# Will this change to a Trainium2 kernel pass its check?

The kernel runs 3 model parts in a row (persimmon, moonl, qwen317) on the 8 cores of one Trainium2 chip. It is written with Tile and Bass and kept as a source tree under src/, which a build step joins into one file. The check builds it, runs it in the instruction-level simulator with the race detector on, and compares the outputs with a reference. The source before the change passes.

## The change

~~~diff
--- a/src/common/places.py
+++ b/src/common/places.py
@@ -19,9 +19,9 @@
     "w_o": (16, *(W + 24 + 16 * a for a in range(4))),
     "w_up": (16, *(W + 88.5 + 16 * m for m in range(2))),
     "w_down": (8, W, W + 8, W + 16, W + 120.5),
-    "h": (24, A), "b_qkv": (1.5, A + 59.5), "bias": (1.5, W + 124.5), "moments": (1 / 32, W + 126), "first_moments": (1 / 32, W + 126.125), "all_moments": (1 / 16, W + 126.25), "b_col": (1, W + 126.5),
+    "h": (24, A), "b_qkv": (1.5, A + 59.5), "bias": (1.5, W + 124.5), "moments": (1 / 32, A + 56.5), "first_moments": (1 / 32, A + 56.625), "all_moments": (1 / 16, A + 56.75), "b_col": (1, A + 57),
     "x": (4, *(W + 88.5 + 4 * i for i in range(6))), "n1": (4, *(W + 112.5 + 4 * i for i in range(3))),
-    "qkT": (6, A + 24), "v": (3, A + 30), "sq": (2, A + 33, A + 35), "qn": (2, A + 37, A + 39), "turned": (1, A + 41, A + 42),
+    "qT": (6, A + 24), "kT": (3, W + 126.5), "v": (3, A + 30), "sq": (2, A + 33, A + 35), "qn": (2, A + 37, A + 39), "turned": (1, A + 41, A + 42),
     "tmp": (2, A + 43, A + 45), "p": (1.5, A + 47, A + 48.5, A + 50), "pT": (1.5, A + 51.5, A + 53, A + 54.5),
     "one": (1 / 32, *(A + 56 + i / 32 for i in range(16))), "mix_out": (3, A + 56.5), "mix_in": (3, A + 59.5),
     "cs": (0.5, A + 33), "gains": (0.5, A + 35),
@@ -44,7 +44,7 @@
 }
 QWEN = {
     "k_past": (4, W + 106.5, W + 110.5, W + 84, A + 10), "v_past": (16, W),
-    "kT": (8, W + 16, A + 24), "q_w_qkv": (16, W + 60), "q_w_o": (8, W + 76),
+    "q_kT": (8, W + 16, A + 24), "q_w_qkv": (16, W + 60), "q_w_o": (8, W + 76),
     "q_sums": (1 / 32, A + 61), "q_sq": (1, A + 22.5), "q_n": (4, W + 119), "q_hT_own": (0.5, W + 123), "q_hT": (4, W + 24),
     "q_h": (4, W + 31), "q_part": (1, W + 35), "q_arrived": (8, W + 36), "q_y2": (1, W + 44), "q_one": (0.125, W + 45),
     "q_qk": (1, W + 45.125), "q_u": (1, W + 46.125), "q_t": (1, W + 47.125), "q_sq2": (1, W + 48.125), "q_qkv": (0.75, W + 49.125),
--- a/src/persimmon/attention.py
+++ b/src/persimmon/attention.py
@@ -3,16 +3,14 @@
 from src.common.arena import Banks
 from src.common.types import BF, CORES, F32, P
 from src.persimmon import config as c
-from src.persimmon import heads, ln1, qkv
+from src.persimmon import heads, ln1, loads, qkv
 BEHIND, AHEAD = 2, 2
 def scores(ctx, plan, i, h, ring):
     nc, n = ctx.nc, 128 * (i + 1)
-    pair, lo = h // 2, 64 * (h % 2)
-    q = plan.qkT[lo : lo + 64, pair, 128 * i : 128 * i + 128]
     s = ring.next([P, max(n, 512)], F32)
     for a in range(0, n, 512):
         b = min(a + 512, n)
-        nc.tensor.matmul(s[:, a:b], q, plan.qkT[lo : lo + 64, c.PAIRS + pair, a:b], start=True, stop=b < n)
+        nc.tensor.matmul(s[:, a:b], plan.qT[:, h, 128 * i : 128 * i + 128], plan.kT[:, h // 2, a:b], start=True, stop=b < n)
     nc.tensor.matmul(s[:, n - 128 : n], ctx.const.ident[:], ctx.const.mask[:], start=False, stop=True)
     return s
 def turn_p(ctx, i, p, ps_t):
@@ -26,7 +24,8 @@
         ctx.nc.tensor.matmul(out[lo : lo + 64, :], plan.v[:, k, 64 * h : 64 * h + 64], pT[:, k, :], start=k == 0, stop=k == i)
 def run(ctx, plan, begin_next):
     nc = ctx.nc
-    plan.qkT = ctx.tile("qkT", [P, 2 * c.PAIRS, c.TOKENS], BF)
+    plan.qT, plan.kT = ctx.tile("qT", [P, c.MY_HEADS, c.TOKENS], BF), ctx.tile("kT", [P, c.PAIRS, c.TOKENS], BF)
+    nc.vector.memset(plan.qT[:], 0.0)
     plan.v = ctx.tile("v", [P, c.TILES, c.MY_COLS], BF)
     plan.send = ctx.tile("mix_out", [P, CORES, c.PAIRS, c.TILES, 16], BF)
     plan.h = ctx.tile("h", [P, c.KT, c.TOKENS], BF)
@@ -54,6 +53,8 @@
             ln1.transpose(ctx, plan, 0, normed[0], half, early, on)
         ln1.share_moments(ctx, plan)
         order.behind(ctx, ctx.const.widen_first(), plan.own_moments, "DVE takes the moments ahead of the vectors")
+        ctx.stream.hold(plan.moments_arrived)
+        loads.o(ctx, plan)
         qkv.bias_rows(ctx, plan, Banks(ctx, "bias", [6, 7]))
         qkv.scale_weights(ctx, plan)
         for i in range(AHEAD):
--- a/src/persimmon/ln1.py
+++ b/src/persimmon/ln1.py
@@ -12,7 +12,7 @@
     own = ctx.tile("moments", [c.MY_TOKENS, 2], F32)
     plan.own_moments = moments(ctx, plan.x, own)
     plan.moments = ctx.tile("all_moments", [P, c.TILES, 2], F32)
-    exchange.gather(ctx, "moments", plan.moments[:], own[:], "R (i j) f -> S (R j) i f", j=OWN)
+    plan.moments_arrived = exchange.gather(ctx, "moments", plan.moments[:], own[:], "R (i j) f -> S (R j) i f", j=OWN)
 def rows(ctx, plan, i):
     n = ctx.tile("n1", [P, c.WIDTH], BF)
     if i == 0:
--- a/src/persimmon/qkv.py
+++ b/src/persimmon/qkv.py
@@ -31,7 +31,10 @@
         if n % 2:
             nc.tensor.matmul(out[:], self.ctx.const.ones[:], plan.bias[:, lo:hi, :], start=False, stop=True)
 def transpose(ctx, plan, i, rows, ps_t):
-    ps = ps_t.next([P, 4, P], BF)
+    ps, cols = ps_t.next([P, 4, P], BF), slice(128 * i, 128 * i + 128)
     turn.blocks(ctx, ps, rows, 0, 4)
-    evac.copy(ctx, plan.qkT[:, :, 128 * i : 128 * i + 128], ps[:], on="act")
+    evac.copy(ctx, plan.kT[:, :, cols], ps[:, 2:4, :], on="act")
+    for par, on in enumerate(("act", "dve")):
+        half = slice(64 * par, 64 * par + 64)
+        evac.copy(ctx, plan.qT[half, par::2, cols], ps[half, 0:2, :], on=on)
 
--- a/src/qwen317/loads.py
+++ b/src/qwen317/loads.py
@@ -22,7 +22,7 @@
     return k_past
 def turn_keys(ctx, plan, quarter, k_past, ring):
     if quarter == 0:
-        plan.kT = [ctx.tile("kT", [P, 8, c.PAST], BF) for _ in range(2)]
+        plan.kT = [ctx.tile("q_kT", [P, 8, c.PAST], BF) for _ in range(2)]
     for b in range(0, 4, 2):
         ps = ring.next([P, 2, c.PAST], BF)
         for a in range(2):
--- a/src/schedule.py
+++ b/src/schedule.py
@@ -26,7 +26,6 @@
     loads.own_rows(ctx, plan)
     loads.biases(ctx, plan)
     ctx.const.rest(ctx)
-    loads.o(ctx, plan)
     attention.run(ctx, plan, oproj.begin(ctx, plan))
     loads.up(ctx, plan)
     loads.down(ctx, plan)
~~~

## Review

The diff moves the moments tiles, splits qkT into qT and kT, and delays loads.o behind a hold. What does src/common/places.py lay over the addresses W + 126 to W + 129.5, A + 24 to A + 30 and A + 56 to A + 60?

~~~text
$ cat -n src/common/places.py | sed -n '1,80p'
1	SBUF_KB = 207.5
2	W, A = 16.5, 145.0
3	def _const(byte, size):
4	    return (size / 1024, byte / 1024)
5	CONST = {
6	    "ident": _const(0, 256), "mask": _const(256, 256), "ones": _const(512, 256), "pick": _const(768, 32),
7	    "vec": _const(800, 480), "eps": (32 / 1024, 1280 / 1024, 1312 / 1024), "own16": _const(1344, 32), "own": _const(1376, 192),
8	    "source": _const(9248, 64), "vec_rows": _const(1632, 256), "vec_raw": _const(1888, 256), "pick_i": _const(2848, 1152),
9	    "stats": (160 / 1024, *((2144 + 160 * i) / 1024 for i in range(4))),
10	    "rows": _const(4000, 4096),
11	    "x_own": _const(8096, 4096),
12	    "q_raw": _const(8096, 1024), "own_row": _const(9120, 64), "head": _const(9184, 32), "head_block": _const(9216, 32),
13	    "table": _const(12192, 3072), "swing": _const(15264, 1536),
14	    "m_turn_k": _const(12192, 512), "m_turn_q": _const(12704, 512), "m_cs": _const(13216, 256),
15	    "q_table": _const(13472, 2048), "of_batch": _const(15520, 1024),
16	}
17	PERSIMMON = {
18	    "w_qkv_in": (24, W + 24), "w_qkv": (24, W),
19	    "w_o": (16, *(W + 24 + 16 * a for a in range(4))),
20	    "w_up": (16, *(W + 88.5 + 16 * m for m in range(2))),
21	    "w_down": (8, W, W + 8, W + 16, W + 120.5),
22	    "h": (24, A), "b_qkv": (1.5, A + 59.5), "bias": (1.5, W + 124.5), "moments": (1 / 32, W + 126), "first_moments": (1 / 32, W + 126.125), "all_moments": (1 / 16, W + 126.25), "b_col": (1, W + 126.5),
23	    "x": (4, *(W + 88.5 + 4 * i for i in range(6))), "n1": (4, *(W + 112.5 + 4 * i for i in range(3))),
24	    "qkT": (6, A + 24), "v": (3, A + 30), "sq": (2, A + 33, A + 35), "qn": (2, A + 37, A + 39), "turned": (1, A + 41, A + 42),
25	    "tmp": (2, A + 43, A + 45), "p": (1.5, A + 47, A + 48.5, A + 50), "pT": (1.5, A + 51.5, A + 53, A + 54.5),
26	    "one": (1 / 32, *(A + 56 + i / 32 for i in range(16))), "mix_out": (3, A + 56.5), "mix_in": (3, A + 59.5),
27	    "cs": (0.5, A + 33), "gains": (0.5, A + 35),
28	    "x1": (8, A + 24), "n2": (4, A + 32), "h2": (3, A + 36), "h2_all": (24, A),
29	    "hid": (12, A + 39), "relu": (1.5, A + 51, A + 52.5, A + 54), "y0": (4, A + 51),
30	    "part": (6, A + 56, A + 32), "arrived": (6, *(A + 6 * a for a in range(4))),
31	}
32	MOONL = {
33	    "m_w_q": (54, W + 24), "m_w_kv": (10.5, W + 78),
34	    "m_w_lift": (18, W + 88.5), "m_w_kT": (9, W + 106.5),
35	    "m_w_o": (12, W, W + 12, A + 39),
36	    "m_w_gu": (24, W + 24), "m_w_down": (12, W + 48),
37	    "m_n1": (3, W + 115.5), "m_h": (2, W + 118.5), "m_lat_own": (1, W + 120.5), "m_lat": (5, A), "m_latT": (5, A + 5),
38	    "m_qT": (2, A + 10), "m_rot": (1.5, A + 12), "m_t1": (3, A + 13.5), "m_t2": (3, W + 121.5), "m_rotT": (1, W + 124.5),
39	    "m_qL": (5.75, A + 32), "m_p": (1.25, A + 56, A + 57.25, A + 58.5), "m_pT": (2, A + 18, A + 20), "m_mixL": (5.75, A + 24),
40	    "m_mixT": (2, A + 30), "m_one": (1 / 32, *(A + 55 + i / 32 for i in range(16))), "m_sq": (1, A + 38),
41	    "m_x3": (6, A + 32), "m_n3": (3, A + 39), "m_h3": (2, A + 42), "m_h3_all": (15, W + 88.5),
42	    "m_hid": (5, A + 44), "m_th": (1.25, A + 10, A + 11.25), "m_gate": (1.25, A + 12.5, A + 13.75),
43	    "m_part": (3, A + 55, A + 58), "m_arrived": (3, A, A + 3, A + 6, A + 16, A + 19), "m_y1": (3, W + 116),
44	}
45	QWEN = {
46	    "k_past": (4, W + 106.5, W + 110.5, W + 84, A + 10), "v_past": (16, W),
47	    "kT": (8, W + 16, A + 24), "q_w_qkv": (16, W + 60), "q_w_o": (8, W + 76),
48	    "q_sums": (1 / 32, A + 61), "q_sq": (1, A + 22.5), "q_n": (4, W + 119), "q_hT_own": (0.5, W + 123), "q_hT": (4, W + 24),
49	    "q_h": (4, W + 31), "q_part": (1, W + 35), "q_arrived": (8, W + 36), "q_y2": (1, W + 44), "q_one": (0.125, W + 45),
50	    "q_qk": (1, W + 45.125), "q_u": (1, W + 46.125), "q_t": (1, W + 47.125), "q_sq2": (1, W + 48.125), "q_qkv": (0.75, W + 49.125),
51	    "q_qm": (1, W + 50), "q_p": (1, W + 51), "q_pT": (1, W + 52), "q_dot": (0.5, W + 53), "q_fresh": (0.0625, W + 53.5),
52	    "q_mix": (0.125, W + 53.625),
53	}
54	PLACES = CONST | PERSIMMON | MOONL | QWEN
~~~

Lines 2, 18 to 26 show W + 128.5 equals A; kT (3 KB) ends at W + 129.5, so it crosses the first KB of h. The moments tiles and b_col lie inside mix_out. Hazards: these two overlaps, and the late w_o load. In which order does attention.py allocate and use them?

~~~text
$ cat -n src/persimmon/attention.py | sed -n '1,80p'
1	from concourse import mybir
2	from src.common import evac, order, softmax, turn
3	from src.common.arena import Banks
4	from src.common.types import BF, CORES, F32, P
5	from src.persimmon import config as c
6	from src.persimmon import heads, ln1, qkv
7	BEHIND, AHEAD = 2, 2
8	def scores(ctx, plan, i, h, ring):
9	    nc, n = ctx.nc, 128 * (i + 1)
10	    pair, lo = h // 2, 64 * (h % 2)
11	    q = plan.qkT[lo : lo + 64, pair, 128 * i : 128 * i + 128]
12	    s = ring.next([P, max(n, 512)], F32)
13	    for a in range(0, n, 512):
14	        b = min(a + 512, n)
15	        nc.tensor.matmul(s[:, a:b], q, plan.qkT[lo : lo + 64, c.PAIRS + pair, a:b], start=True, stop=b < n)
16	    nc.tensor.matmul(s[:, n - 128 : n], ctx.const.ident[:], ctx.const.mask[:], start=False, stop=True)
17	    return s
18	def turn_p(ctx, i, p, ps_t):
19	    ps, pT = ps_t.next([P, c.TILES, P], BF), ctx.tile("pT", [P, c.TILES, P], BF)
20	    turn.blocks(ctx, ps, p, 0, i + 1)
21	    evac.copy(ctx, pT[:, : i + 1, :], ps[:, : i + 1, :], on="act")
22	    return pT
23	def mix(ctx, plan, i, h, pT, out):
24	    lo = 64 * (h % 2)
25	    for k in range(i + 1):
26	        ctx.nc.tensor.matmul(out[lo : lo + 64, :], plan.v[:, k, 64 * h : 64 * h + 64], pT[:, k, :], start=k == 0, stop=k == i)
27	def run(ctx, plan, begin_next):
28	    nc = ctx.nc
29	    plan.qkT = ctx.tile("qkT", [P, 2 * c.PAIRS, c.TOKENS], BF)
30	    plan.v = ctx.tile("v", [P, c.TILES, c.MY_COLS], BF)
31	    plan.send = ctx.tile("mix_out", [P, CORES, c.PAIRS, c.TILES, 16], BF)
32	    plan.h = ctx.tile("h", [P, c.KT, c.TOKENS], BF)
33	    ps_qk, ps_v, ps_t, ps_m = (Banks(ctx, name, [bank]) for name, bank in (("qk", 0), ("v", 1), ("turn", 6), ("mix", 7)))
34	    one_bank, two_banks, ps_ln = Banks(ctx, "s", [2, 3, 4]), Banks(ctx, "s2", [2, 4]), Banks(ctx, "ln1", [5])
35	    early, waiting, turned_p, turned, normed = Banks(ctx, "ln1", [2, 3, 4, 5]), [], [], {}, {}
36	    def turn_next():
37	        i, h, p = waiting.pop(0)
38	        turned_p.append((i, h, turn_p(ctx, i, p, ps_t)))
39	    def mix_next():
40	        i, h, pT = turned_p.pop(0)
41	        if h % 2 == 0:
42	            plan.out = ps_m.next([P, P], F32)
43	        mix(ctx, plan, i, h, pT, plan.out)
44	        if h % 2:
45	            evac.copy(ctx, plan.send[:, :, h // 2, i, :], plan.out[:].rearrange("p (s j) -> p s j", j=16), on="dve")
46	    def after_quarter(project, n):
47	        if n == 1:
48	            turned[project.i] = heads.norm_and_turn(ctx, plan, project.i, project.qk)
49	        if n == 3:
50	            evac.copy(ctx, plan.v[:, project.i, :], project.v[:, 0, :], on="act")
51	    with ctx.tc.manual_schedule(engines={mybir.EngineType.PE}):
52	        normed[0] = ln1.rows(ctx, plan, 0)
53	        for half, on in enumerate(("act", "dve")):
54	            ln1.transpose(ctx, plan, 0, normed[0], half, early, on)
55	        ln1.share_moments(ctx, plan)
56	        order.behind(ctx, ctx.const.widen_first(), plan.own_moments, "DVE takes the moments ahead of the vectors")
57	        qkv.bias_rows(ctx, plan, Banks(ctx, "bias", [6, 7]))
58	        qkv.scale_weights(ctx, plan)
59	        for i in range(AHEAD):
60	            project = qkv.Project(ctx, plan, i, ps_qk, ps_v)
61	            for n in range(4):
62	                project.quarter(n)
63	                if i:
64	                    after_quarter(project, n)
65	            normed[i + 1] = ln1.rows(ctx, plan, i + 1)
66	            if i == 0:
67	                heads.tables(ctx, plan)
68	                for n in range(4):
69	                    after_quarter(project, n)
70	            for half, on in enumerate(("act", "dve")):
71	                ln1.transpose(ctx, plan, i + 1, normed[i + 1], half, early, on)
72	        normed[AHEAD + 1] = ln1.rows(ctx, plan, AHEAD + 1)
73	        for i in range(c.TILES):
74	            qkv.transpose(ctx, plan, i, turned[i], ps_t)
75	            project = qkv.Project(ctx, plan, i + AHEAD, ps_qk, ps_v) if i + AHEAD < c.TILES else None
76	            for h in range(c.MY_HEADS):
77	                n, ahead = 128 * (i + 1), i + AHEAD + 1
78	                s = scores(ctx, plan, i, h, one_bank if n <= 512 else two_banks)
79	                p, one = ctx.tile("p", [P, c.TOKENS], BF), ctx.tile("one", [P, 4], F32)
80	                softmax.rows(ctx, p[:, :n], s[:, :n], one, nc.vector)
~~~

How does src/common/arena.py place a tile, and what does it do when two tiles overlap?

~~~text
$ cat -n src/common/arena.py | sed -n '1,80p'
1	from contextlib import ExitStack
2	from src.common.places import PLACES, SBUF_KB
3	KB = 1024
4	BANK = 2 * KB
5	SIZE = {"bfloat16": 2, "float32": 4}
6	class Arena:
7	    def __init__(self, tc):
8	        self.stack, self.count, self.turns = ExitStack(), 0, {}
9	        self.sb = self.stack.enter_context(tc.sbuf_pool(name="arena", bufs=1))
10	        self.ps = self.stack.enter_context(tc.psum_pool(name="banks", bufs=1))
11	    def _tag(self, name):
12	        self.count += 1
13	        return f"{name}_{self.count}"
14	    def tile(self, name, shape, dtype):
15	        size, *slots = PLACES[name]
16	        turn = self.turns[name] = self.turns.get(name, -1) + 1
17	        offset, need = int(slots[turn % len(slots)] * KB), SIZE[dtype.name]
18	        for n in shape[1:]:
19	            need *= n
20	        assert need <= size * KB and offset + need <= SBUF_KB * KB and offset % 32 == 0, (name, need, size, offset)
21	        return self.sb.tile(shape, dtype, name=name, tag=self._tag(name), offset=offset)
22	    def bank(self, name, shape, dtype, bank):
23	        return self.ps.tile(shape, dtype, name=name, tag=self._tag(name), offset=bank * BANK)
24	    def close(self):
25	        self.stack.close()
26	class Banks:
27	    def __init__(self, ctx, name, banks):
28	        self.mem, self.name, self.banks, self.turn = ctx.mem, name, list(banks), 0
29	    def next(self, shape, dtype):
30	        bank = self.banks[self.turn % len(self.banks)]
31	        self.turn += 1
32	        return self.mem.bank(self.name, shape, dtype, bank)
~~~

arena.py lines 14 to 23 give each tile its own tag at a fixed offset and leave overlap to the pool; attention.py lines 29 to 32 allocate mix_out and h before share_moments at line 55. Which pages of docs tell what happens when a tile is placed over the bytes of an earlier one?

~~~text
$ grep -rnE 'overlap|offset=|same bytes|same address' docs
(library or docs, not printed)
~~~

The grep in docs pointed to 02-tile.md lines 48 to 71: offset tiles may overlap, and the waits hang on a tile's first write. Does the order of allocation or of first writes count?

~~~text
$ cat -n docs/trainium-docs/programming-models/02-tile.md | sed -n '44,72p'
(library or docs, not printed)
~~~

02-tile.md lines 48 to 62: a first write waits for the last use of tiles written earlier on its bytes. What does ln1.py write into moments, first_moments and all_moments, and where does it write h, whose first KB kT now crosses?

~~~text
$ cat -n src/persimmon/ln1.py | sed -n '1,60p'
1	from src.common import evac, exchange, norms, turn
2	from src.common.types import ALU, BF, F32, OWN, P
3	from src.persimmon import config as c
4	def moments(ctx, x, out):
5	    n, st = x.shape[0], ctx.tile("stats", [P, 40], F32)
6	    per, mv = st[:, 0:24].rearrange("p (a b) -> p a b", b=6), st[:n, 24:26]
7	    norms.moments(ctx, [x[:, 512 * k : 512 * k + 512] for k in range(4)], n, per, mv)
8	    last = ctx.nc.vector.tensor_copy(out[:, 0:1], mv[:, 0:1])
9	    norms.inverse_root(ctx, out[:, 1:2], mv[:, 1:2], c.EPS)
10	    return last
11	def share_moments(ctx, plan):
12	    own = ctx.tile("moments", [c.MY_TOKENS, 2], F32)
13	    plan.own_moments = moments(ctx, plan.x, own)
14	    plan.moments = ctx.tile("all_moments", [P, c.TILES, 2], F32)
15	    exchange.gather(ctx, "moments", plan.moments[:], own[:], "R (i j) f -> S (R j) i f", j=OWN)
16	def rows(ctx, plan, i):
17	    n = ctx.tile("n1", [P, c.WIDTH], BF)
18	    if i == 0:
19	        m = ctx.tile("first_moments", [P, 2], F32)
20	        moments(ctx, plan.xs[0], m)
21	    else:
22	        m = plan.moments[:, i, :]
23	    plan.last_norm = ctx.nc.vector.tensor_scalar(n[:], plan.xs[i][:], m[:, 0:1], m[:, 1:2], ALU.subtract, ALU.mult)
24	    return n
25	def transpose(ctx, plan, i, n, half, ring, on):
26	    ps = ring.next([P, 8, P], BF)
27	    turn.blocks(ctx, ps, n, 8 * half, 8, c.KT)
28	    evac.copy(ctx, plan.h[:, 8 * half : 8 * half + 8, 128 * i : 128 * i + 128], ps[:], on=on)
~~~

Which instructions of qkv.py read h, the b_col and bias tiles, and which write qkT, and when?

~~~text
$ cat -n src/persimmon/qkv.py | sed -n '1,60p'
1	from src.common import evac, order, turn
2	from src.common.types import BF, F32, P
3	from src.persimmon import config as c
4	def scale_weights(ctx, plan):
5	    plan.w_qkv = ctx.tile("w_qkv", [P, 3, c.KT, c.MY_COLS], BF)
6	    for k in range(c.KT):
7	        mul = ctx.nc.vector.tensor_scalar_mul(plan.w_qkv[:, :, k, :], plan.w_in[:, :, k, :], ctx.const.col("persimmon_g_a", k))
8	        order.behind(ctx, mul, plan.own_moments, "DVE takes the own moments first")
9	def bias_rows(ctx, plan, ring):
10	    nc = ctx.nc
11	    col = ctx.tile("b_col", [P, c.KT, 32], BF)
12	    nc.vector.memset(col[:], 0.0)
13	    nc.vector.tensor_copy(col[:, :, 0:1], ctx.const.raw_cols("persimmon_b_a", c.KT).unsqueeze(2))
14	    plan.bias = ctx.tile("bias", [P, 3, c.MY_COLS], BF)
15	    for lo, hi in ((0, 2), (2, 3)):
16	        ps = ring.next([P, hi - lo, c.MY_COLS], F32)
17	        for k in range(c.KT):
18	            g = k % 4
19	            nc.tensor.matmul(ps[32 * g : 32 * g + 32], col[:, k, :], plan.w_in[:, lo:hi, k, :], start=k < 4, stop=g > 0 and k >= c.KT - 4)
20	        nc.tensor.matmul(ps[0:32], ctx.const.ident[0:1, 0:32], plan.b_qkv[:, lo:hi], start=False, stop=True)
21	        evac.copy(ctx, plan.bias[:, lo:hi, :], ps[:])
22	class Project:
23	    def __init__(self, ctx, plan, i, ps_qk, ps_v):
24	        self.ctx, self.plan, self.i = ctx, plan, i
25	        self.qk, self.v = ps_qk.next([P, 2, c.MY_COLS], F32), ps_v.next([P, 1, c.MY_COLS], F32)
26	    def quarter(self, n):
27	        nc, plan, i = self.ctx.nc, self.plan, self.i
28	        out, lo, hi = ((self.qk, 0, 2), (self.v, 2, 3))[n // 2]
29	        for k in range(8 * (n % 2), 8 * (n % 2) + 8):
30	            nc.tensor.matmul(out[:], plan.h[:, k, 128 * i : 128 * i + 128], plan.w_qkv[:, lo:hi, k, :], start=k == 0, stop=False)
31	        if n % 2:
32	            nc.tensor.matmul(out[:], self.ctx.const.ones[:], plan.bias[:, lo:hi, :], start=False, stop=True)
33	def transpose(ctx, plan, i, rows, ps_t):
34	    ps = ps_t.next([P, 4, P], BF)
35	    turn.blocks(ctx, ps, rows, 0, 4)
36	    evac.copy(ctx, plan.qkT[:, :, 128 * i : 128 * i + 128], ps[:], on="act")
~~~

What stands in the rest of attention.py: the last reads of kT, of mix_out, and begin_next?

~~~text
$ cat -n src/persimmon/attention.py | sed -n '72,120p'
72	        normed[AHEAD + 1] = ln1.rows(ctx, plan, AHEAD + 1)
73	        for i in range(c.TILES):
74	            qkv.transpose(ctx, plan, i, turned[i], ps_t)
75	            project = qkv.Project(ctx, plan, i + AHEAD, ps_qk, ps_v) if i + AHEAD < c.TILES else None
76	            for h in range(c.MY_HEADS):
77	                n, ahead = 128 * (i + 1), i + AHEAD + 1
78	                s = scores(ctx, plan, i, h, one_bank if n <= 512 else two_banks)
79	                p, one = ctx.tile("p", [P, c.TOKENS], BF), ctx.tile("one", [P, 4], F32)
80	                softmax.rows(ctx, p[:, :n], s[:, :n], one, nc.vector)
81	                waiting.append((i, h, p))
82	                if len(waiting) > BEHIND:
83	                    turn_next()
84	                if project:
85	                    project.quarter(h)
86	                    after_quarter(project, h)
87	                if h < 2 and ahead < c.TILES:
88	                    ln1.transpose(ctx, plan, ahead, normed[ahead], h, ps_ln, "act")
89	                if h == 2 and ahead + 1 < c.TILES:
90	                    normed[ahead + 1] = ln1.rows(ctx, plan, ahead + 1)
91	                if len(turned_p) > (0 if project else 1):
92	                    mix_next()
93	                if i >= c.TILES - 2 and h % 2:
94	                    begin_next.pop(0)()
95	        while waiting or turned_p:
96	            if waiting:
97	                turn_next()
98	            mix_next()
99	        for begin in begin_next:
100	            begin()
~~~

h is written at ln1.py line 28 and still read by Project.quarter (qkv.py line 30) after transpose fills kT. Which values do PAIRS, TOKENS, KT, TILES and MY_HEADS have, deciding whether kT really reaches h?

~~~text
$ grep -rnE = src/persimmon/config.py
2:TOKENS, WIDTH, HEADS, HEAD, HIDDEN = 768, 2048, 32, 64, 8192
3:ROT = 16
4:EPS = 1e-5
5:SCALE = 0.125
6:TILES = TOKENS // 128
7:KT = WIDTH // 128
8:MY_HEADS = HEADS // CORES
9:PAIRS = MY_HEADS // 2
10:MY_COLS = MY_HEADS * HEAD
11:MY_TOKENS = TILES * OWN
12:MY_HIDDEN = HIDDEN // CORES
13:HT = MY_HIDDEN // 128
14:EIGHT = ("core_a", "core_b", "hbm")
15:SHARDS = {
~~~

config.py gives TOKENS 768 and KT 16, PAIRS from CORES. What value has CORES in types.py?

~~~text
$ grep -rnE 'CORES|OWN|P =|P,|GROUP' src/common/types.py
7:CORES = 8
8:GROUP = [list(range(CORES))]
9:P = 128
10:OWN = P // CORES
~~~

CORES is 8, so MY_HEADS is 4 and PAIRS 2, and kT needs 2 x 768 x 2 = 3072 bytes. kT covers 143.0 to 146.0 KB and h covers 145.0 to 169.0 KB. 02-tile.md line 48 gives the allocator's rule. Does the check stop on this pair?

## Verdict

1. The change splits qkT into qT and kT, puts the moments tiles and b_col inside mix_out, and issues loads.o behind the moments exchange.
2. Before, qkT lay at A + 24, just after h (24 KB at A). Now kT lies at W + 126.5 = 143.0 KB and ends at 146.0 KB, while h starts at 145.0 KB: 1 KB is shared.
3. h is first written by ln1.transpose (attention.py line 54). kT is first written by qkv.transpose for tile 0 (line 74). By 02-tile.md line 48 that copy waits for the last use of h, Project.quarter for tile 5, called at line 85 with i = 3.
4. PE is in program order (line 51). scores for tile 0 (line 78) reads kT and stands ahead of that Project. PE waits for the copy, the copy waits for PE: a cycle. Were allocation the order, h would wait for kT and the cycle would remain.
5. mix_out: its first write (line 45, i = 0, h = 1) waits for ln1.rows of tile 5 (line 90, i = 1), which needs x and the n1 slot of tile 2, transposed at line 71. No cycle was seen there.
6. w_o lies at W + 24 over w_qkv_in; its readers scale_weights and bias_rows also followed loads.o before. The effects of the hold were not read through, so this stays open and weighs less than step 4.

Forecast: deadlock.

## The check

~~~text
tile_stack_persimmon_moonl_qwen317.py: 42 modules, 1417 lines
E   concourse.bass_interp.DeadlockException: Deadlock detected!
E   Tile source_3075 (needed by I-3081, InstMemset from src/qwen317/loads.py:42) is waiting for a slot of tag 'source_492' of pool 'arena' (bufs=1); live tiles on the bytes of that tag's free slots: x_own_141.
E   Tile own_row_3076 (needed by I-3085, InstMemset from src/qwen317/loads.py:45) is waiting for a slot of tag 'own_row_493' of pool 'arena' (bufs=1); live tiles on the bytes of that tag's free slots: x_own_141.
E   Tile head_3077 (needed by I-3098, InstMemset from src/qwen317/loads.py:49) is waiting for a slot of tag 'head_494' of pool 'arena' (bufs=1); live tiles on the bytes of that tag's free slots: x_own_141.
E   Tile head_block_3099 (needed by I-3100, InstMemset from src/qwen317/loads.py:52) is waiting for a slot of tag 'head_block_495' of pool 'arena' (bufs=1); live tiles on the bytes of that tag's free slots: x_own_141.
E   Tile q_raw_3140 (needed by I-3141, InstDMACopy from src/common/stream.py:20) is waiting for a slot of tag 'q_raw_504' of pool 'arena' (bufs=1); live tiles on the bytes of that tag's free slots: x_own_141.
E   Tile of_batch_3074 (needed by I-3078, InstMemset from src/qwen317/loads.py:39) is waiting for a slot of tag 'of_batch_491' of pool 'arena' (bufs=1); live tiles on the bytes of that tag's free slots: swing_360.
E   Tile kT_198 (needed by I-488, InstTensorCopy from src/common/evac.py:7) is waiting for a slot of tag 'kT_23' of pool 'arena' (bufs=1); live tiles on the bytes of that tag's free slots: h_202.
E   Tile w_up_1306 (needed by I-1307, InstDMACopy from src/common/stream.py:9) is waiting for a slot of tag 'w_up_246' of pool 'arena' (bufs=1); live tiles on the bytes of that tag's free slots: n1_481, n1_584.
E   Tile w_down_1308 (needed by I-1309, InstDMACopy from src/common/stream.py:9) is waiting for a slot of tag 'w_down_247' of pool 'arena' (bufs=1); live tiles on the bytes of that tag's free slots: w_qkv_304.
E   Tile w_down_1310 (needed by I-1311, InstDMACopy from src/common/stream.py:9) is waiting for a slot of tag 'w_down_248' of pool 'arena' (bufs=1); live tiles on the bytes of that tag's free slots: w_qkv_304.
E   Tile w_down_1312 (needed by I-1313, InstDMACopy from src/common/stream.py:9) is waiting for a slot of tag 'w_down_249' of pool 'arena' (bufs=1); live tiles on the bytes of that tag's free slots: w_qkv_304.
E   Tile m_cs_1318 (needed by I-1323, InstDMACopy from src/common/stream.py:9) is waiting for a slot of tag 'm_cs_253' of pool 'arena' (bufs=1); live tiles on the bytes of that tag's free slots: table_359.
E   If tiles on the same bytes must be live at the same time, give one of them other bytes, for example with offset= or a larger ring window.
Core 0 deadlocked waiting for tile slot source_3075 (space=SB, bytes=8192, tag=Some("source_492_arena_95")) in I-3081
Core 0 deadlocked waiting for tile slot own_row_3076 (space=SB, bytes=8192, tag=Some("own_row_493_arena_95")) in I-3085
Core 0 deadlocked waiting for tile slot head_3077 (space=SB, bytes=4096, tag=Some("head_494_arena_95")) in I-3098
Core 0 deadlocked waiting for tile slot head_block_3099 (space=SB, bytes=4096, tag=Some("head_block_495_arena_95")) in I-3100
Core 0 deadlocked waiting for tile slot q_raw_3140 (space=SB, bytes=131072, tag=Some("q_raw_504_arena_95")) in I-3141
Core 0 deadlocked waiting for tile slot q_raw_3140 (space=SB, bytes=131072, tag=Some("q_raw_504_arena_95")) in I-3142
Core 0 deadlocked waiting for tile slot q_raw_3140 (space=SB, bytes=131072, tag=Some("q_raw_504_arena_95")) in I-3143
Core 0 deadlocked waiting for tile slot q_raw_3140 (space=SB, bytes=131072, tag=Some("q_raw_504_arena_95")) in I-3144
Core 0 deadlocked waiting for tile slot q_raw_3140 (space=SB, bytes=131072, tag=Some("q_raw_504_arena_95")) in I-3145
Core 0 deadlocked waiting for tile slot q_raw_3140 (space=SB, bytes=131072, tag=Some("q_raw_504_arena_95")) in I-3146
Core 0 deadlocked waiting for tile slot of_batch_3074 (space=SB, bytes=131072, tag=Some("of_batch_491_arena_95")) in I-3078
Core 0 deadlocked waiting for tile slot kT_198 (space=SB, bytes=393216, tag=Some("kT_23_arena_95")) in I-488
Core 0 deadlocked waiting for tile slot w_up_1306 (space=SB, bytes=2097152, tag=Some("w_up_246_arena_95")) in I-1307
Core 0 deadlocked waiting for tile slot w_down_1308 (space=SB, bytes=1048576, tag=Some("w_down_247_arena_95")) in I-1309
Core 0 deadlocked waiting for tile slot w_down_1310 (space=SB, bytes=1048576, tag=Some("w_down_248_arena_95")) in I-1311
Core 0 deadlocked waiting for tile slot w_down_1312 (space=SB, bytes=1048576, tag=Some("w_down_249_arena_95")) in I-1313
Core 0 deadlocked waiting for tile slot m_cs_1318 (space=SB, bytes=16384, tag=Some("m_cs_253_arena_95")) in I-1323
(cores stuck: [0]; every core's waits and its program are in check.log)
1 failed
~~~

## Finding the cause

The message answers the question: kT_198 waits on h_202. The slots at W + 88.5 start 0.5 KB above the end of w_o, W + 88. Which lines of src/ create the tiles x, n1, bias, w_up, w_down and w_o, in case a shift of x, n1 and bias reaches other tiles?

~~~text
$ grep -rnE '"(x|n1|bias|w_up|w_down|w_o|m_w_kv)"' src
src/moonl/loads.py:7:    plan.w_kv = ctx.tile("m_w_kv", [P, c.KT, c.LAT + c.ROT], BF)
src/common/places.py:19:    "w_o": (16, *(W + 24 + 16 * a for a in range(4))),
src/common/places.py:20:    "w_up": (16, *(W + 88.5 + 16 * m for m in range(2))),
src/common/places.py:21:    "w_down": (8, W, W + 8, W + 16, W + 120.5),
src/common/places.py:22:    "h": (24, A), "b_qkv": (1.5, A + 59.5), "bias": (1.5, W + 124.5), "moments": (1 / 32, A + 56.5), "first_moments": (1 / 32, A + 56.625), "all_moments": (1 / 16, A + 56.75), "b_col": (1, A + 57),
src/common/places.py:23:    "x": (4, *(W + 88.5 + 4 * i for i in range(6))), "n1": (4, *(W + 112.5 + 4 * i for i in range(3))),
src/common/places.py:33:    "m_w_q": (54, W + 24), "m_w_kv": (10.5, W + 78),
src/persimmon/attention.py:58:        qkv.bias_rows(ctx, plan, Banks(ctx, "bias", [6, 7]))
src/persimmon/loads.py:7:        plan.xs[i] = ctx.tile("x", [P, c.WIDTH], BF)
src/persimmon/loads.py:35:    plan.w_o = columns(ctx, "persimmon_w_o", "w_o", [P, c.KT, 512], 4, "(k p) c -> p k c")
src/persimmon/loads.py:37:    plan.w_up = columns(ctx, "persimmon_w_up", "w_up", [P, c.KT, 512], 2, "(p k) c -> p k c")
src/persimmon/loads.py:39:    plan.w_down = columns(ctx, "persimmon_w_down", "w_down", [P, c.HT, 512], 4, "(k p) c -> p k c")
src/persimmon/qkv.py:14:    plan.bias = ctx.tile("bias", [P, 3, c.MY_COLS], BF)
src/persimmon/ln1.py:17:    n = ctx.tile("n1", [P, c.WIDTH], BF)
~~~

Which later lines read plan.xs or plan.bias, and could hold those tiles beyond attention?

~~~text
$ grep -rnE '\.xs|plan\.bias|plan\.kT|plan\.qT' src
src/qwen317/attention.py:14:        nc.tensor.matmul(s[32 * g : 32 * g + 32, :], qm[:, b, :], plan.kT[b // 8][:, b % 8, :], start=b < c.GROUPS,
src/qwen317/loads.py:25:        plan.kT = [ctx.tile("q_kT", [P, 8, c.PAST], BF) for _ in range(2)]
src/qwen317/loads.py:32:        evac.copy(ctx, plan.kT[quarter // 2][:, at : at + 2, :], ps[:])
src/moonl/query.py:7:    plan.qT, ring = ctx.tile("m_qT", [P, c.HEADS, n], BF), Banks(ctx, "m_q", [4, 5])
src/moonl/query.py:13:        evac.copy(ctx, plan.qT[:, lo : lo + 6, :], ps[:])
src/moonl/query.py:38:                nc.tensor.matmul(ps[:, a, :], plan.w_kT[:, h, 128 * k : 128 * k + 128], plan.qT[:, h, :], start=True, stop=True)
src/persimmon/plan.py:3:        self.xs = {}
src/persimmon/attention.py:13:        nc.tensor.matmul(s[:, a:b], plan.qT[:, h, 128 * i : 128 * i + 128], plan.kT[:, h // 2, a:b], start=True, stop=b < n)
src/persimmon/attention.py:27:    plan.qT, plan.kT = ctx.tile("qT", [P, c.MY_HEADS, c.TOKENS], BF), ctx.tile("kT", [P, c.PAIRS, c.TOKENS], BF)
src/persimmon/attention.py:28:    nc.vector.memset(plan.qT[:], 0.0)
src/persimmon/loads.py:7:        plan.xs[i] = ctx.tile("x", [P, c.WIDTH], BF)
src/persimmon/loads.py:8:        ctx.stream.load(plan.xs[i][:], ctx.ins["persimmon_x"][128 * i : 128 * i + 128, :])
src/persimmon/qkv.py:14:    plan.bias = ctx.tile("bias", [P, 3, c.MY_COLS], BF)
src/persimmon/qkv.py:21:        evac.copy(ctx, plan.bias[:, lo:hi, :], ps[:])
src/persimmon/qkv.py:32:            nc.tensor.matmul(out[:], self.ctx.const.ones[:], plan.bias[:, lo:hi, :], start=False, stop=True)
src/persimmon/qkv.py:36:    evac.copy(ctx, plan.kT[:, :, cols], ps[:, 2:4, :], on="act")
src/persimmon/qkv.py:39:        evac.copy(ctx, plan.qT[half, par::2, cols], ps[half, 0:2, :], on=on)
src/persimmon/ln1.py:20:        moments(ctx, plan.xs[0], m)
src/persimmon/ln1.py:23:    plan.last_norm = ctx.nc.vector.tensor_scalar(n[:], plan.xs[i][:], m[:, 0:1], m[:, 1:2], ALU.subtract, ALU.mult)
~~~

The creators of x, n1 and bias are loads.py line 7, ln1.py line 17 and qkv.py line 14. xs is read at ln1.py lines 20 and 23, bias at qkv.py line 32, so neither outlives attention. w_o ends at W + 88. Does kT at W + 125.5, with x, n1 and bias half a KB lower, cure the wait on h?

The message names kT_198, needed by the copy of src/common/evac.py line 7, as waiting for bytes of the live tile h_202. The change placed kT, 3 KB, at W + 126.5 in places.py, so it ends at W + 129.5, 1 KB past A = W + 128.5, where h starts. qkv.transpose for tile 0 (attention.py line 74) writes kT, while Project still reads h up to tile 5 (line 85, i = 3). PE keeps program order, and scores (line 78) needs kT before those reads of h, so h is never released. The other tiles in the list likely wait behind this stop. Between bias, which ends at W + 126, and A there are 2.5 KB, and no persimmon tile lies on the 0.5 KB between w_o, which ends at W + 88, and x; m_w_kv of moonl (10.5 KB at W + 78) covers it.

~~~diff
--- a/src/common/places.py
+++ b/src/common/places.py
@@ -19,9 +19,9 @@
     "w_o": (16, *(W + 24 + 16 * a for a in range(4))),
     "w_up": (16, *(W + 88.5 + 16 * m for m in range(2))),
     "w_down": (8, W, W + 8, W + 16, W + 120.5),
-    "h": (24, A), "b_qkv": (1.5, A + 59.5), "bias": (1.5, W + 124.5), "moments": (1 / 32, A + 56.5), "first_moments": (1 / 32, A + 56.625), "all_moments": (1 / 16, A + 56.75), "b_col": (1, A + 57),
-    "x": (4, *(W + 88.5 + 4 * i for i in range(6))), "n1": (4, *(W + 112.5 + 4 * i for i in range(3))),
-    "qT": (6, A + 24), "kT": (3, W + 126.5), "v": (3, A + 30), "sq": (2, A + 33, A + 35), "qn": (2, A + 37, A + 39), "turned": (1, A + 41, A + 42),
+    "h": (24, A), "b_qkv": (1.5, A + 59.5), "bias": (1.5, W + 124), "moments": (1 / 32, A + 56.5), "first_moments": (1 / 32, A + 56.625), "all_moments": (1 / 16, A + 56.75), "b_col": (1, A + 57),
+    "x": (4, *(W + 88 + 4 * i for i in range(6))), "n1": (4, *(W + 112 + 4 * i for i in range(3))),
+    "qT": (6, A + 24), "kT": (3, W + 125.5), "v": (3, A + 30), "sq": (2, A + 33, A + 35), "qn": (2, A + 37, A + 39), "turned": (1, A + 41, A + 42),
     "tmp": (2, A + 43, A + 45), "p": (1.5, A + 47, A + 48.5, A + 50), "pT": (1.5, A + 51.5, A + 53, A + 54.5),
     "one": (1 / 32, *(A + 56 + i / 32 for i in range(16))), "mix_out": (3, A + 56.5), "mix_in": (3, A + 59.5),
     "cs": (0.5, A + 33), "gains": (0.5, A + 35),
~~~

places.py now puts kT between bias and h, and the build should end without the deadlock. The check then likely passes; the less certain part is the shared bytes of all_moments and mix_out, whose first write must wait for the last ln1.rows.

~~~text
tile_stack_persimmon_moonl_qwen317.py: 42 modules, 1417 lines
Relative error of output 0 in the simulator: 3.826e-03
Relative error of output 1 in the simulator: 5.262e-03
Relative error of output 2 in the simulator: 5.652e-03
1 passed
~~~

## Why

In src/common/places.py the change put kT, 3 KB, at W + 126.5, so it ended 1 KB past A = W + 128.5, where h starts. The copy in qkv.transpose for tile 0 writes kT, and scores for tile 0 reads it on PE, which keeps program order in attention.py, ahead of Project matmuls that still read h. Tile's scheduler stopped the build with kT_198 waiting on live h_202. With kT at W + 125.5, ending at A, and x, n1 and bias each 0.5 KB lower, the check passed. All four moved together, so the runs do not test kT's move alone. In these runs, the build stopped when the key tile shared bytes with h while reads of h were still ahead, and the check passed when the two lay on separate bytes.

Read before the verdict: src/common/places.py:1-80, src/persimmon/attention.py:1-80, src/common/arena.py:1-80, docs/trainium-docs/programming-models/02-tile.md:44-72, src/persimmon/ln1.py:1-60, src/persimmon/qkv.py:1-60, src/persimmon/attention.py:72-120.
